# Will this change to a Trainium2 kernel pass its check?

The kernel runs 4 model parts in a row (moonenc, mixerb, ret350, qwenmoe) on the 8 cores of one Trainium2 chip. It is written with Tile and Bass and kept as a source tree under src/, which a build step joins into one file. The check builds it, runs it in the instruction-level simulator with the race detector on, and compares the outputs with a reference. The source before the change passes.

## The change

~~~diff
--- a/src/mixerb/rows.py
+++ b/src/mixerb/rows.py
@@ -1,9 +1,13 @@
 from src.common import norm
 from src.common.types import ALU
 from src.mixerb.config import EPS, FIRST, OWN, WIDTH
-def emit(k, s, t, done, first):
+def emit(k, s, t, y0, ready, done, first):
     nc = k.nc
     xm, mv = t["xm"], k.c["mv"][0:OWN]
+    nc.vector.wait_ge(*ready)
+    nc.vector.tensor_copy(xm[:, 0:FIRST], y0).then_inc(s.dve, 1)
+    first += 1
+    nc.vector.wait_ge(s.dve, first)
     norm.moments(k, s, [xm[:, 0:FIRST], xm[:, 0 : WIDTH - FIRST]], EPS, first)
     nc.vector.tensor_copy(xm[:, FIRST:WIDTH], xm[:, 0 : WIDTH - FIRST]).then_inc(s.dve, 1)
     nc.vector.wait_ge(s.dve, first + 5)
@@ -14,5 +18,5 @@
     bias = t["b_t0"]
     nc.vector.scalar_tensor_tensor(t["hm"], t["part"], mv[:, 3:4], bias, op0=ALU.mult, op1=ALU.add).then_inc(s.dve, 1)
     done[s.pool, 1] = [k.c["mv"], k.c["minus_half"]]
-    done[s.dve, first + 7] = [t["xm"], k.c["stats"], k.c["mv"], t["part"], t["hm"], t["g_t0"], t["b_t0"]]
+    done[s.dve, first + 7] = [t["xm"], k.c["stats"], k.c["mv"], t["part"], t["hm"], t["g_t0"], t["b_t0"], k.arena.pairs[3][:]]
 
--- a/src/moonenc/ffn.py
+++ b/src/moonenc/ffn.py
@@ -1,11 +1,13 @@
 from src.common.consts import pick
-from src.common.types import ACT, ALU
+from src.common.types import ACT
 from src.moonenc.config import FB, NB, OWN, WIDTH
+from src.moonenc.output import seed
 GROUPS = [(0, 5), (5, 9), (9, 13)]
-def emit(k, s, t, w, i, whole, to, done):
+def emit(k, s, n, t, w, i, done):
     nc, a = k.nc, k.arena
     banks = [a.bank(1, 0), a.bank(1, 1), a.bank(2, 0)]
     out = a.bank(3, 0)[:, 0:WIDTH]
+    nc.tensor.wait_ge(n.act, 1)
     for g, (lo, hi) in enumerate(GROUPS):
         ps = banks[g][:, 0 : (hi - lo) * OWN]
         by_block = ps.rearrange("p (m t) -> p m t", t=OWN)
@@ -19,16 +21,14 @@
         nc.scalar.wait_ge(s.pe, g + 1)
         nc.scalar.activation(t["hid"][:, lo:hi, 0:OWN], by_block, ACT.Gelu_apprx_tanh).then_inc(s.act, 1)
     nc.tensor.matmul(out, k.c["ones"][0:1, :], t["b_down"][:, i, :], start=True, stop=False)
+    seed(k, t, out, False)
     for g, (lo, hi) in enumerate(GROUPS):
         nc.tensor.wait_ge(s.act, g + 1)
         for m in range(lo, hi):
             mm = nc.tensor.matmul(out, t["hid"][:, m, :], w["w_down"][:, m, :], start=False, stop=m == FB - 1)
     mm.then_inc(s.pe, 1)
-    nc.vector.wait_ge(s.pe, 4)
-    nc.vector.tensor_tensor(to, out[0:OWN], t["x"], op=ALU.add).then_inc(s.dve, 1)
-    nc.vector.wait_ge(s.dve, 1)
     done[s.pe, 3] = [t["hT"], w["w_up"], t["b_up"], k.c["ident"]]
     done[s.act, 3] = [t["hid"], a.pairs[1][:], a.pairs[2][:]]
-    done[s.pe, 4] = [t["hid"], w["w_down"], t["b_down"], k.c["ones"], *(p[:] for p in a.pairs[1:4])]
-    done[s.dve, 1] = [t["x"], whole, a.pairs[3][:]]
+    done[s.pe, 4] = [t["hid"], t["x"], w["w_down"], t["b_down"], k.c["ones"], k.c["ident32"], *(p[:] for p in a.pairs[1:4])]
+    return out[0:OWN]
 
--- a/src/moonenc/normed.py
+++ b/src/moonenc/normed.py
@@ -1,10 +1,19 @@
 from src.common import norm, transposes, warm
 from src.common.types import ALU
 from src.moonenc.config import EPS, KB, NB, OWN
-def emit(k, s, t, x, gain, done, first=(0, 0, 0), fillers=13, rows=None):
-    nc, a, (pe, dve, pool) = k.nc, k.arena, first
+def emit(k, s, t, x, gain, done, ready=None, first=(0, 0, 0, 0), fillers=13, rows=None):
+    nc, a, (pe, act, dve, pool) = k.nc, k.arena, first
     ps = a.bank16(0, 0)[0:KB, 0 : NB * OWN].rearrange("p (b t) -> p b t", t=OWN)
-    norm.moments(k, s, [x], EPS, dve)
+    if ready:
+        nc.vector.wait_ge(*ready)
+        norm.moments(k, s, [x], EPS, dve)
+        nc.scalar.wait_ge(s.dve, dve + 1)
+        nc.scalar.copy(t["x"], x).then_inc(s.act, 1)
+        nc.vector.wait_ge(s.act, act + 1)
+        x = t["x"]
+        done[s.act, act + 1] = [t["x"]]
+    else:
+        norm.moments(k, s, [x], EPS, dve)
     if rows is not None:
         turned = a.bank16(0, 1)[0:KB, 0 : NB * 4].rearrange("p (b g) -> p b g", g=4)
         transposes.blocks(nc, turned, rows, k.c["ident"], KB, strided=True).then_inc(s.pe, 1)
--- a/src/moonenc/output.py
+++ b/src/moonenc/output.py
@@ -1,20 +1,20 @@
 from src.common import transposes
-from src.common.types import ALU
 from src.moonenc.config import KB, NB, OWN, WIDTH
+def seed(k, t, out, start):
+    k.nc.tensor.matmul(out, k.c["ident32"][0:OWN, :], t["x"], start=start, stop=False)
 def emit(k, s, t, w, done):
     nc, a = k.nc, k.arena
     flip = a.bank16(1, 1)[0:KB, 0 : NB * OWN].rearrange("p (b t) -> p b t", t=OWN)
     out = a.bank(1, 0)[:, 0:WIDTH]
+    seed(k, t, out, True)
     transposes.blocks(nc, flip, w["mix_all"], k.c["ident"], KB, strided=True).then_inc(s.pe, 1)
     nc.vector.wait_ge(s.pe, 1)
     nc.vector.tensor_copy(t["hT"][:, :, 0:OWN], flip).then_inc(s.dve, 1)
     nc.tensor.wait_ge(s.dve, 1)
     for b in range(NB):
-        mm = nc.tensor.matmul(out, t["hT"][:, b, :], w["w_o"][:, b, :], start=b == 0, stop=b == NB - 1)
+        mm = nc.tensor.matmul(out, t["hT"][:, b, :], w["w_o"][:, b, :], start=False, stop=b == NB - 1)
     mm.then_inc(s.pe, 1)
-    nc.vector.wait_ge(s.pe, 2)
-    nc.vector.tensor_tensor(t["x"], out[0:OWN], t["x"], op=ALU.add).then_inc(s.dve, 1)
-    nc.vector.wait_ge(s.dve, 2)
-    done[s.dve, 2] = [t["hT"], t["x"], a.pairs[1][:]]
-    done[s.pe, 2] = [w["mix_all"], t["hT"], w["w_o"], k.c["ident"], a.pairs[1][:]]
+    done[s.dve, 1] = [t["hT"]]
+    done[s.pe, 2] = [w["mix_all"], t["hT"], t["x"], w["w_o"], k.c["ident"], k.c["ident32"], a.pairs[1][:]]
+    return out[0:OWN]
 
--- a/src/moonenc/qkv.py
+++ b/src/moonenc/qkv.py
@@ -1,6 +1,6 @@
 from src.moonenc.config import HEAD, NB, OWN, WIDTH
-def emit(k, s, t, w, done, first=(0, 0)):
-    nc, a, (pe, dve) = k.nc, k.arena, first
+def emit(k, s, t, w, done, first=(0, 0, 0)):
+    nc, a, (pe, act, dve) = k.nc, k.arena, first
     banks = {"w_k": a.bank(1, 0), "w_q": a.bank(1, 1), "w_v": a.bank(2, 0)}
     out = {n: t["qkv"][:, :, HEAD * i : HEAD * i + HEAD] for i, n in enumerate(("w_q", "w_k", "w_v"))}
     for n, ps in banks.items():
@@ -15,7 +15,7 @@
     nc.vector.tensor_copy(out["w_v"], by_head(banks["w_v"])).then_inc(s.dve, 1)
     done[s.pe, pe + 3] = [t["hT"], w["w_q"], w["w_k"], w["w_v"], *(a.pairs[i][:] for i in (1, 2))]
     done[s.dve, dve + 2] = [t["qkv"], a.pairs[1][:], a.pairs[2][:]]
-    done[s.act, 1] = [t["qkv"], a.pairs[1][:]]
+    done[s.act, act + 1] = [t["qkv"], a.pairs[1][:]]
 def by_head(ps):
     return ps[0:OWN, 0:WIDTH].rearrange("p (h e) -> p h e", e=HEAD)
 
--- a/src/moonenc/run.py
+++ b/src/moonenc/run.py
@@ -21,15 +21,15 @@
         attention.emit(k, k.ticks[2], k.ticks[0], t, w, done)
     how = "R (S i) (j e) -> S (j i) (R e)"
     exchange.scatter(k, f"heads{i}", w["mix_all"], t["mix"].rearrange("p c e -> p (c e)"), how, sizes={"i": 16, "j": CHUNKS})
-def rest(k, t, w, i, whole, to, done):
-    output.emit(k, k.ticks[0], t, w, done)
-    normed.emit(k, k.ticks[1], t, t["x"], t["gain"][:, 1, i, :], done)
-    ffn.emit(k, k.ticks[2], t, w, i, whole, to, done)
+def rest(k, t, w, i, done):
+    out = output.emit(k, k.ticks[0], t, w, done)
+    normed.emit(k, k.ticks[1], t, out, t["gain"][:, 1, i, :], done, ready=(k.ticks[0].pe, 2))
+    return ffn.emit(k, k.ticks[2], k.ticks[1], t, w, i, done), (k.ticks[2].pe, 4)
 def layer_to_layer(k, t, w, w_next):
     with ticks.section(k, "encoder") as done:
-        rest(k, t, w, 0, t["x"], t["x"], done)
-        normed.emit(k, k.ticks[0], t, t["x"], t["gain"][:, 0, 1, :], done, first=(2, 2, 0))
-        qkv.emit(k, k.ticks[1], t, w_next, done, first=(1, 5))
+        out, ready = rest(k, t, w, 0, done)
+        normed.emit(k, k.ticks[0], t, out, t["gain"][:, 0, 1, :], done, ready=ready, first=(2, 0, 1, 0))
+        qkv.emit(k, k.ticks[1], t, w_next, done, first=(1, 1, 5))
         early.take(k, [w[n] for n in ("w_o", "w_up", "w_down")] + [w_next[n] for n in ("w_q", "w_k", "w_v")], [t["qkv"]])
     send_heads(k, t, w_next, 1)
     early.look(k, 0, 3, act=True)
--- a/src/schedule.py
+++ b/src/schedule.py
@@ -65,6 +65,8 @@
         moonenc.heads_out(k, me, layers[0], 0)
         ret350_load.fade(k, rt, (0, 1, 2))
         tables.load(k, ACT.Gelu_apprx_tanh)
+        early.look(k, 1)
+        early.look(k, 1, act=True)
         warm.run(k, 12, 3)
         stream.issue(k, nc.sync, l1, after="heads0")
         mixerb_load.small(k, mx)
@@ -81,8 +83,8 @@
         warm.run(k, 10, 3)
         stream.issue(k, nc.sync, lm[7:12], after="heads1")
         with ticks.section(k, "encoder_mixer") as done:
-            moonenc.rest(k, me, layers[1], 1, mx["xm"], mx["xm"][:, 0:416], done)
-            mixerb_rows.emit(k, k.ticks[0], mx, done, first=2)
+            y0, ready = moonenc.rest(k, me, layers[1], 1, done)
+            mixerb_rows.emit(k, k.ticks[0], mx, y0, ready, done, first=1)
             early.take(k, [layers[1][n] for n in ("w_o", "w_up", "w_down")] + [mx["g_t0"], mx["b_t0"]], [mx["hm"]])
         mixerb.send_rows(k, mx)
         ret350_load.pick_rows(k, rt)
~~~

## Review

The change moves residual adds into PSUM matmuls and shifts semaphore counts in moonenc and mixerb rows. How does src/moonenc/run.py order the calls it edits?

~~~text
$ cat -n src/moonenc/run.py | sed -n '1,60p'
1	from src.common import early, exchange, ticks
2	from src.moonenc import attention, ffn, normed, output, qkv, turn
3	from src.moonenc.config import BLOCK, CHUNKS, HEAD
4	def start(k, t, w):
5	    k.nc.vector.memset(t["hT"], 0.0)
6	    k.nc.vector.memset(t["hid"], 0.0)
7	    k.nc.vector.memset(t["qkv"][:, :, 3 * HEAD : BLOCK], 1.0)
8	    with ticks.section(k, "encoder_start") as done:
9	        normed.emit(k, k.ticks[0], t, t["x16"], t["gain"][:, 0, 0, :], done, fillers=4, rows=t["gain_rows"])
10	        qkv.emit(k, k.ticks[1], t, w, done)
11	    send_heads(k, t, w, 0)
12	    k.nc.vector.memset(t["qT"], 0.0)
13	    k.nc.vector.memset(t["kT"], 0.0)
14	    k.nc.vector.tensor_copy(t["x"], t["x16"])
15	def send_heads(k, t, w, i):
16	    how = "R (j i) (S e) -> S (R i) j e"
17	    exchange.scatter(k, f"qkv{i}", w["qkv_all"], t["qkv"].rearrange("p h e -> p (h e)"), how, sizes={"i": 16})
18	def heads_out(k, t, w, i):
19	    with ticks.section(k, "head") as done:
20	        turn.emit(k, k.ticks[0], t, w, done)
21	        attention.emit(k, k.ticks[2], k.ticks[0], t, w, done)
22	    how = "R (S i) (j e) -> S (j i) (R e)"
23	    exchange.scatter(k, f"heads{i}", w["mix_all"], t["mix"].rearrange("p c e -> p (c e)"), how, sizes={"i": 16, "j": CHUNKS})
24	def rest(k, t, w, i, whole, to, done):
25	    output.emit(k, k.ticks[0], t, w, done)
26	    normed.emit(k, k.ticks[1], t, t["x"], t["gain"][:, 1, i, :], done)
27	    ffn.emit(k, k.ticks[2], t, w, i, whole, to, done)
28	def layer_to_layer(k, t, w, w_next):
29	    with ticks.section(k, "encoder") as done:
30	        rest(k, t, w, 0, t["x"], t["x"], done)
31	        normed.emit(k, k.ticks[0], t, t["x"], t["gain"][:, 0, 1, :], done, first=(2, 2, 0))
32	        qkv.emit(k, k.ticks[1], t, w_next, done, first=(1, 5))
33	        early.take(k, [w[n] for n in ("w_o", "w_up", "w_down")] + [w_next[n] for n in ("w_q", "w_k", "w_v")], [t["qkv"]])
34	    send_heads(k, t, w_next, 1)
35	    early.look(k, 0, 3, act=True)
36	    early.look(k, 0, 1, 2)
~~~

The printed lines show rest runs output, normed and ffn on ticks 0, 1 and 2 in one section, then normed again on ticks 0 with offsets. What do the instructions and counts in normed.py look like before the change?

~~~text
$ cat -n src/moonenc/normed.py | sed -n '1,60p'
1	from src.common import norm, transposes, warm
2	from src.common.types import ALU
3	from src.moonenc.config import EPS, KB, NB, OWN
4	def emit(k, s, t, x, gain, done, first=(0, 0, 0), fillers=13, rows=None):
5	    nc, a, (pe, dve, pool) = k.nc, k.arena, first
6	    ps = a.bank16(0, 0)[0:KB, 0 : NB * OWN].rearrange("p (b t) -> p b t", t=OWN)
7	    norm.moments(k, s, [x], EPS, dve)
8	    if rows is not None:
9	        turned = a.bank16(0, 1)[0:KB, 0 : NB * 4].rearrange("p (b g) -> p b g", g=4)
10	        transposes.blocks(nc, turned, rows, k.c["ident"], KB, strided=True).then_inc(s.pe, 1)
11	        pe, dve = pe + 1, dve + 1
12	        nc.vector.wait_ge(s.pe, pe)
13	        nc.vector.tensor_copy(t["gain"].rearrange("p j l b -> p b (j l)"), turned).then_inc(s.dve, 1)
14	        done[s.pe, pe] = [rows]
15	    norm.apply(k, s, x, t["h"], pool + 1)
16	    warm.fill(k, fillers, 2)
17	    nc.tensor.wait_ge(s.dve, dve + 4)
18	    transposes.blocks(nc, ps, t["h"], k.c["ident"], KB, strided=True).then_inc(s.pe, 1)
19	    nc.vector.wait_ge(s.pe, pe + 1)
20	    nc.vector.tensor_tensor(t["hT"][:, :, 0:OWN], ps, gain.unsqueeze(2).to_broadcast([KB, NB, OWN]), op=ALU.mult).then_inc(s.dve, 1)
21	    nc.tensor.wait_ge(s.dve, dve + 5)
22	    done[s.dve, dve + 5] = [x, k.c["stats"], k.c["mv"], t["h"], t["hT"], t["gain"], a.pairs[0][:]]
23	    done[s.pool, pool + 1] = [k.c["mv"], k.c["minus_half"]]
24	    done[s.pe, pe + 1] = [t["h"], k.c["ident"], k.c["zeros"], a.pairs[0][:], a.pairs[2][:]]
~~~

Which files make up src/, and where do norm, the constants and the plans lie?

~~~text
$ wc -l src/*
     1 src/NAME
   206 src/build.py
    44 src/common/arena.py
    25 src/common/columns.py
    28 src/common/consts.py
    18 src/common/early.py
    46 src/common/exchange.py
    28 src/common/fold.py
    37 src/common/norm.py
    14 src/common/split.py
    22 src/common/stream.py
     2 src/common/tables.py
    11 src/common/ticks.py
     7 src/common/transposes.py
    10 src/common/types.py
     9 src/common/warm.py
     8 src/main.py
    93 src/mixerb/channels.py
    14 src/mixerb/config.py
    24 src/mixerb/load.py
    41 src/mixerb/plan.py
    17 src/mixerb/rows.py
    19 src/mixerb/run.py
    35 src/mixerb/tokens.py
    76 src/moonenc/attention.py
    16 src/moonenc/config.py
    33 src/moonenc/ffn.py
    36 src/moonenc/load.py
    24 src/moonenc/normed.py
    19 src/moonenc/output.py
    55 src/moonenc/plan.py
    20 src/moonenc/qkv.py
    36 src/moonenc/run.py
    34 src/moonenc/turn.py
    72 src/qwenmoe/attention.py
    15 src/qwenmoe/config.py
    43 src/qwenmoe/load.py
    28 src/qwenmoe/output.py
    58 src/qwenmoe/plan.py
    59 src/qwenmoe/project.py
    30 src/qwenmoe/rows.py
    27 src/qwenmoe/run.py
    25 src/ret350/config.py
    84 src/ret350/ffn.py
   111 src/ret350/head.py
    74 src/ret350/load.py
    58 src/ret350/mix.py
    95 src/ret350/plan.py
    19 src/ret350/rows.py
    26 src/ret350/run.py
   133 src/schedule.py
  2065 total
~~~

Normed.py hands x to norm.moments. What do norm.moments and norm.apply increment, and on which engines?

~~~text
$ cat -n src/common/norm.py | sed -n '1,37p'
1	from src.common import warm
2	from src.common.types import ALU
3	def moments(k, s, parts, eps, dve):
4	    nc, n, rows = k.nc, len(parts), rows_of(parts[0])
5	    stats, mv = k.c["stats"][rows], k.c["mv"][rows]
6	    for i, part in enumerate(parts):
7	        nc.vector.bn_stats(stats[:, 6 * i : 6 * i + 6], part).then_inc(s.dve, 1)
8	    nc.vector.wait_ge(s.dve, dve + n)
9	    nc.vector.bn_aggr(mv[:, 0:2], stats[:, 0 : 6 * n]).then_inc(s.dve, 1)
10	    nc.vector.wait_ge(s.dve, dve + n + 1)
11	    nc.vector.tensor_scalar(mv[:, 2:3], mv[:, 1:2], eps, None, op0=ALU.add).then_inc(s.dve, 1)
12	    nc.gpsimd.wait_ge(s.dve, dve + n + 2)
13	    power(k, s, mv[:, 3:4], mv[:, 2:3])
14	def apply(k, s, x, h, pool):
15	    mv = k.c["mv"][rows_of(x)]
16	    k.nc.vector.wait_ge(s.pool, pool)
17	    k.nc.vector.tensor_scalar(h, x, mv[:, 0:1], mv[:, 3:4], op0=ALU.subtract, op1=ALU.mult).then_inc(s.dve, 1)
18	def power(k, s, out, x):
19	    half = k.c["minus_half"][rows_of(x), 0 : x.shape[1]]
20	    k.nc.gpsimd.tensor_tensor(out, x, half, op=ALU.pow).then_inc(s.pool, 1)
21	def rows_of(x):
22	    return slice(x.start_partition(), x.start_partition() + x.shape[0])
23	def columns(k, s, ps, squares, col, scale, eps, pe, dve, pool, spare):
24	    nc, n = k.nc, squares[0].shape[1]
25	    total, diag = ps[0:n, n : n + 1], col[0:n, 2 : 2 + n]
26	    for i, sq in enumerate(squares):
27	        mm = nc.tensor.matmul(total, sq, k.c["ones"][:, 0:1], start=i == 0, stop=i == len(squares) - 1)
28	    mm.then_inc(s.pe, 1)
29	    nc.vector.wait_ge(s.pe, pe + 1)
30	    nc.vector.tensor_scalar(col[0:n, 0:1], total, scale, eps, op0=ALU.mult, op1=ALU.add).then_inc(s.dve, 1)
31	    nc.gpsimd.wait_ge(s.dve, dve + 1)
32	    power(k, s, col[0:n, 1:2], col[0:n, 0:1])
33	    nc.vector.wait_ge(s.pool, pool + 1)
34	    nc.vector.tensor_scalar(diag, k.c["ident32"][0:n, 0:n], col[0:n, 1:2], None, op0=ALU.mult).then_inc(s.dve, 1)
35	    warm.fill(k, 4, spare)
36	    nc.tensor.wait_ge(s.dve, dve + 2)
37	    nc.tensor.matmul(ps[:, 0:n], k.c["ones32"][0:n, :], diag, start=True, stop=True).then_inc(s.pe, 1)
~~~

Norm.moments gives three vector steps for one part, four for two, and then one gpsimd step. The change uses k.c ident32 as a matmul operand. What shape and type do ident32 and the other constants have?

~~~text
$ cat -n src/common/consts.py | sed -n '1,28p'
1	from src.common import columns
2	from src.common.types import ALU, BF16, F32
3	def plan():
4	    return [
5	        ("ident", [128, 128], BF16),
6	        ("ones", [128, 128], BF16),
7	        ("zeros", [128, 128], BF16),
8	        ("minus_half", [128, 8], F32),
9	        ("ones32", [64, 128], F32),
10	        ("ident32", [128, 128], F32),
11	        ("stats", [128, 24], F32),
12	        ("mv", [128, 8], F32),
13	        ("first", [128, 2], F32),
14	        ("seen", [1, 2], F32),
15	        *columns.plan(),
16	    ]
17	def build(nc, c):
18	    nc.gpsimd.memset(c["zeros"], 0.0)
19	    nc.gpsimd.memset(c["ones"], 1.0)
20	    nc.gpsimd.memset(c["minus_half"], -0.5)
21	    nc.gpsimd.affine_select(
22	        c["ident"], c["ones"], pattern=[[-1, 128]], compare_op=ALU.is_equal, fill=0.0, base=0, channel_multiplier=1
23	    )
24	def build_late(nc, c):
25	    nc.vector.tensor_copy(c["ident32"], c["ident"])
26	    nc.vector.memset(c["ones32"], 1.0)
27	def pick(c, rows, lo, hi, width):
28	    return c["ident"][0:rows, lo:hi].unsqueeze(2).to_broadcast([rows, hi - lo, width])
~~~

The seed matmul multiplies t x by ident32 into PSUM. In which place do moonenc tiles such as x, hT and hid lie, and with what type?

~~~text
$ cat -n src/moonenc/plan.py | sed -n '1,55p'
1	from src.common import arena
2	from src.common.types import BF16, F32
3	from src.moonenc.config import BLOCK, CHUNKS, FB, FF, HEAD, HEADS, KB, NB, OWN, ROT, TOKENS, WIDTH
4	WEIGHTS = [
5	    ("w_q", [KB, NB, WIDTH], BF16),
6	    ("w_k", [KB, NB, WIDTH], BF16),
7	    ("w_v", [KB, NB, WIDTH], BF16),
8	    ("w_o", [KB, NB, WIDTH], BF16),
9	    ("w_up", [KB, NB, FF], BF16),
10	    ("w_down", [128, FB, WIDTH], BF16),
11	]
12	SMALL = [
13	    ("cos", [128, CHUNKS, ROT // 2], BF16),
14	    ("sin", [128, CHUNKS, ROT // 2], BF16),
15	    ("turn_c", [128, CHUNKS, ROT], BF16),
16	    ("turn_s", [128, CHUNKS, ROT], BF16),
17	    ("gain", [KB, 2, 2, NB], BF16),
18	    ("b_up", [FB, 2, 128], BF16),
19	    ("b_down", [1, 2, WIDTH], BF16),
20	]
21	HAND = [
22	    ("x", [OWN, WIDTH], F32),
23	]
24	WORK = [
25	    ("x16", [OWN, WIDTH], BF16),
26	    ("h", [OWN, WIDTH], BF16),
27	    ("hT", [KB, NB, 128], BF16),
28	    ("qkv", [OWN, HEADS, BLOCK], BF16),
29	    ("t1", [128, CHUNKS, 2, ROT], F32),
30	    ("t2", [128, CHUNKS, 2, ROT], F32),
31	    ("qk", [128, CHUNKS, 2, HEAD], BF16),
32	    ("qT", [128, TOKENS], BF16),
33	    ("kT", [128, TOKENS], BF16),
34	    ("nmax", [128, 8], F32),
35	    ("diag", [128, TOKENS], BF16),
36	    ("pT", [128, CHUNKS, TOKENS], BF16),
37	    ("rsum", [128, 8], F32),
38	    ("mix", [128, CHUNKS, HEAD], BF16),
39	    ("hid", [128, FB, 128], BF16),
40	]
41	LAND = [
42	    ("qkv_all", [128, CHUNKS, BLOCK], BF16),
43	    ("mix_all", [OWN, HEADS * HEAD], BF16),
44	]
45	def place(a):
46	    t = a.pack(arena.SMALL_MOONENC, arena.SMALL_MIXERB, SMALL)
47	    t |= a.pack(arena.HAND, arena.WORK, HAND)
48	    t |= a.pack(arena.WORK, arena.SPARE, WORK)
49	    t["gain_rows"] = a.put("gain_rows", [4, WIDTH], BF16, arena.SPARE + 3072)
50	    layers = []
51	    for i, slot in enumerate((arena.SLOT_A, arena.SLOT_B)):
52	        w = a.pack(slot, slot + 37440, [(f"{n}{i}", s, d) for n, s, d in WEIGHTS])
53	        land = a.pack(arena.LAND + i * 2432, arena.LAND_MIXERB, [(f"{n}{i}", s, d) for n, s, d in LAND])
54	        layers.append({n[:-1]: ap for n, ap in (w | land).items()})
55	    return t, layers
~~~

Open hazards: the overwrite of t x by scalar, the PSUM reads of pairs 1 and 3 against later matmuls, and act counts. What order does ffn.py give its banks?

~~~text
$ cat -n src/moonenc/ffn.py | sed -n '1,33p'
1	from src.common.consts import pick
2	from src.common.types import ACT, ALU
3	from src.moonenc.config import FB, NB, OWN, WIDTH
4	GROUPS = [(0, 5), (5, 9), (9, 13)]
5	def emit(k, s, t, w, i, whole, to, done):
6	    nc, a = k.nc, k.arena
7	    banks = [a.bank(1, 0), a.bank(1, 1), a.bank(2, 0)]
8	    out = a.bank(3, 0)[:, 0:WIDTH]
9	    for g, (lo, hi) in enumerate(GROUPS):
10	        ps = banks[g][:, 0 : (hi - lo) * OWN]
11	        by_block = ps.rearrange("p (m t) -> p m t", t=OWN)
12	        nc.tensor.matmul(by_block, t["b_up"][:, i, :], pick(k.c, FB, lo, hi, OWN), start=True, stop=False, skip_group_check=True)
13	        for m in range(lo, hi):
14	            for b in range(NB):
15	                lhs = w["w_up"][:, b, m * 128 : m * 128 + 128]
16	                cols = ps[:, (m - lo) * OWN : (m - lo) * OWN + OWN]
17	                mm = nc.tensor.matmul(cols, lhs, t["hT"][:, b, 0:OWN], start=False, stop=b == NB - 1, skip_group_check=True)
18	        mm.then_inc(s.pe, 1)
19	        nc.scalar.wait_ge(s.pe, g + 1)
20	        nc.scalar.activation(t["hid"][:, lo:hi, 0:OWN], by_block, ACT.Gelu_apprx_tanh).then_inc(s.act, 1)
21	    nc.tensor.matmul(out, k.c["ones"][0:1, :], t["b_down"][:, i, :], start=True, stop=False)
22	    for g, (lo, hi) in enumerate(GROUPS):
23	        nc.tensor.wait_ge(s.act, g + 1)
24	        for m in range(lo, hi):
25	            mm = nc.tensor.matmul(out, t["hid"][:, m, :], w["w_down"][:, m, :], start=False, stop=m == FB - 1)
26	    mm.then_inc(s.pe, 1)
27	    nc.vector.wait_ge(s.pe, 4)
28	    nc.vector.tensor_tensor(to, out[0:OWN], t["x"], op=ALU.add).then_inc(s.dve, 1)
29	    nc.vector.wait_ge(s.dve, 1)
30	    done[s.pe, 3] = [t["hT"], w["w_up"], t["b_up"], k.c["ident"]]
31	    done[s.act, 3] = [t["hid"], a.pairs[1][:], a.pairs[2][:]]
32	    done[s.pe, 4] = [t["hid"], w["w_down"], t["b_down"], k.c["ones"], *(p[:] for p in a.pairs[1:4])]
33	    done[s.dve, 1] = [t["x"], whole, a.pairs[3][:]]
~~~

The ffn lines use banks (1,0), (1,1), (2,0) and (3,0). Its old add, now removed, waited on pe 4. What act and dve counts does qkv.py increment, now sharing the act semaphore of ticks 1 with the new copy?

~~~text
$ cat -n src/moonenc/qkv.py | sed -n '1,20p'
1	from src.moonenc.config import HEAD, NB, OWN, WIDTH
2	def emit(k, s, t, w, done, first=(0, 0)):
3	    nc, a, (pe, dve) = k.nc, k.arena, first
4	    banks = {"w_k": a.bank(1, 0), "w_q": a.bank(1, 1), "w_v": a.bank(2, 0)}
5	    out = {n: t["qkv"][:, :, HEAD * i : HEAD * i + HEAD] for i, n in enumerate(("w_q", "w_k", "w_v"))}
6	    for n, ps in banks.items():
7	        for b in range(NB):
8	            mm = nc.tensor.matmul(ps[:, 0:WIDTH], t["hT"][:, b, :], w[n][:, b, :], start=b == 0, stop=b == NB - 1)
9	        mm.then_inc(s.pe, 1)
10	    nc.vector.wait_ge(s.pe, pe + 1)
11	    nc.vector.tensor_copy(out["w_k"], by_head(banks["w_k"])).then_inc(s.dve, 1)
12	    nc.scalar.wait_ge(s.pe, pe + 2)
13	    nc.scalar.copy(out["w_q"], by_head(banks["w_q"])).then_inc(s.act, 1)
14	    nc.vector.wait_ge(s.pe, pe + 3)
15	    nc.vector.tensor_copy(out["w_v"], by_head(banks["w_v"])).then_inc(s.dve, 1)
16	    done[s.pe, pe + 3] = [t["hT"], w["w_q"], w["w_k"], w["w_v"], *(a.pairs[i][:] for i in (1, 2))]
17	    done[s.dve, dve + 2] = [t["qkv"], a.pairs[1][:], a.pairs[2][:]]
18	    done[s.act, 1] = [t["qkv"], a.pairs[1][:]]
19	def by_head(ps):
20	    return ps[0:OWN, 0:WIDTH].rearrange("p (h e) -> p h e", e=HEAD)
~~~

The qkv lines increment act once. The mixer side is needed because the new row copy begins there. What counts and memory does mixerb/rows.py use before the change?

~~~text
$ cat -n src/mixerb/rows.py | sed -n '1,17p'
1	from src.common import norm
2	from src.common.types import ALU
3	from src.mixerb.config import EPS, FIRST, OWN, WIDTH
4	def emit(k, s, t, done, first):
5	    nc = k.nc
6	    xm, mv = t["xm"], k.c["mv"][0:OWN]
7	    norm.moments(k, s, [xm[:, 0:FIRST], xm[:, 0 : WIDTH - FIRST]], EPS, first)
8	    nc.vector.tensor_copy(xm[:, FIRST:WIDTH], xm[:, 0 : WIDTH - FIRST]).then_inc(s.dve, 1)
9	    nc.vector.wait_ge(s.dve, first + 5)
10	    gain = t["g_t0"]
11	    nc.vector.scalar_tensor_tensor(t["part"], xm, mv[:, 0:1], gain, op0=ALU.subtract, op1=ALU.mult).then_inc(s.dve, 1)
12	    nc.vector.wait_ge(s.pool, 1)
13	    nc.vector.wait_ge(s.dve, first + 6)
14	    bias = t["b_t0"]
15	    nc.vector.scalar_tensor_tensor(t["hm"], t["part"], mv[:, 3:4], bias, op0=ALU.mult, op1=ALU.add).then_inc(s.dve, 1)
16	    done[s.pool, 1] = [k.c["mv"], k.c["minus_half"]]
17	    done[s.dve, first + 7] = [t["xm"], k.c["stats"], k.c["mv"], t["part"], t["hm"], t["g_t0"], t["b_t0"]]
~~~

The rows lines need first + 5, first + 6 and first + 7, which with 2 after the new copy give 7, 8 and 9. The warm-up matmuls follow the changed sections on the tensor engine. What do run and fill in warm.py write?

~~~text
$ cat -n src/common/warm.py | sed -n '1,9p'
1	def run(k, count, pair, half=1):
2	    with k.tc.tile_critical(name="warm", done={(k.warm, 1): [k.c["zeros"], k.arena.pairs[pair][:]]}):
3	        fill(k, count, pair, half).then_inc(k.warm, 1)
4	def fill(k, count, pair, half=1):
5	    moving = k.c["zeros"].unsqueeze(1).to_broadcast([128, 4, 128])
6	    out = k.arena.bank(pair, half).rearrange("p (a b) -> p a b", a=4)
7	    for i in range(count):
8	        mm = k.nc.tensor.matmul(out, k.c["zeros"], moving, start=True, stop=True)
9	    return mm
~~~

Warm writes half 1 of a pair. Since output.py owns the seed and its transposes, what orders the accesses to hT and to both banks there before the change?

~~~text
$ cat -n src/moonenc/output.py | sed -n '1,19p'
1	from src.common import transposes
2	from src.common.types import ALU
3	from src.moonenc.config import KB, NB, OWN, WIDTH
4	def emit(k, s, t, w, done):
5	    nc, a = k.nc, k.arena
6	    flip = a.bank16(1, 1)[0:KB, 0 : NB * OWN].rearrange("p (b t) -> p b t", t=OWN)
7	    out = a.bank(1, 0)[:, 0:WIDTH]
8	    transposes.blocks(nc, flip, w["mix_all"], k.c["ident"], KB, strided=True).then_inc(s.pe, 1)
9	    nc.vector.wait_ge(s.pe, 1)
10	    nc.vector.tensor_copy(t["hT"][:, :, 0:OWN], flip).then_inc(s.dve, 1)
11	    nc.tensor.wait_ge(s.dve, 1)
12	    for b in range(NB):
13	        mm = nc.tensor.matmul(out, t["hT"][:, b, :], w["w_o"][:, b, :], start=b == 0, stop=b == NB - 1)
14	    mm.then_inc(s.pe, 1)
15	    nc.vector.wait_ge(s.pe, 2)
16	    nc.vector.tensor_tensor(t["x"], out[0:OWN], t["x"], op=ALU.add).then_inc(s.dve, 1)
17	    nc.vector.wait_ge(s.dve, 2)
18	    done[s.dve, 2] = [t["hT"], t["x"], a.pairs[1][:]]
19	    done[s.pe, 2] = [w["mix_all"], t["hT"], w["w_o"], k.c["ident"], a.pairs[1][:]]
~~~

Output.py showed the old waits. Which values do OWN, WIDTH, NB and KB have in moonenc?

~~~text
$ grep -rnE = src/moonenc/config.py
1:TOKENS = 640
2:WIDTH = 416
3:HEADS = 8
4:HEAD = 52
5:ROT = 32
6:BLOCK = 160
7:FF = 1664
8:EPS = 1e-05
9:SCALE = 0.138675049
10:OWN = 80
11:KB = 104
12:NB = 4
13:FB = 13
14:CHUNKS = 5
15:SEGMENTS = [(0, 32, 128), (32, 32, 384), (64, 16, 0)]
16:SPLIT = {}
~~~

The config showed an OWN of 80 and WIDTH of 416. Does the changed kernel pass its check?

## Verdict

1. The residual adds become F32 seed matmuls. normed.py takes moments from PSUM and the scalar engine copies that PSUM to x; rows.py copies PSUM to xm.
2. Overwrite of x: old waits were on pe 2 and pe 4. The vector engine still waits for those (ready), bn_stats follows, and scalar waits for dve + 1, so each seed has finished. Apply waits for act + 1; ffn's seed has n.act >= 1.
3. Banks (1,0) and (3,0): scalar's read precedes apply, and normed.py line 21 holds the tensor engine for dve + 5 before ffn or qkv write again. Pair 3 is listed at pe 4, before the later reads, but the warm matmuls use half 1 anyway. rows.py lists pair 3.
4. Counts: ticks 0 dve is 1 + 5 = 6 in the encoder section; in the mixer section first is 1 + 1 = 2, ending at 2 + 7 = 9. Ticks 1 act reaches 1, then 2 in qkv, both on scalar, the second after the tensor wait.
5. Weighs most: the F32 seed in a BF16 group. Shapes are 80 by 128 and 80 by 416, and each group has one start. No line read closes the mixing of types; it stays open and is weighed as likely harmless.

Forecast: passes.

## The check

~~~text
tile_stack_moonenc_mixerb_ret350_qwenmoe.py: 49 modules, 1924 lines
Relative error of output 0 in the simulator: 4.235e-03
Relative error of output 1 in the simulator: 5.064e-03
Relative error of output 2 in the simulator: 7.294e-03
Relative error of output 3 in the simulator: 8.003e-03
1 passed
~~~

## What the pass rests on

The check printed 1 passed, with the largest relative error 8.003e-03 on output 3. What does the check report if the scalar copy in normed.py loses its wait for dve + 1?

The scalar engine's wait for dve + 1 in src/moonenc/normed.py is its link in the section to pe 2 or pe 4: the vector engine passes ready before bn_stats, and bn_stats raises dve. Among other things it guards the read of the PSUM sum while matmuls of output.py or ffn.py still add to it, and the overwrite of t x while the seed matmul still reads it. Without it nothing orders scalar.copy with either of them in the body, so the race detector should report a RaceCondition.

~~~diff
--- a/src/moonenc/normed.py
+++ b/src/moonenc/normed.py
@@ -7,7 +7,6 @@
     if ready:
         nc.vector.wait_ge(*ready)
         norm.moments(k, s, [x], EPS, dve)
-        nc.scalar.wait_ge(s.dve, dve + 1)
         nc.scalar.copy(t["x"], x).then_inc(s.act, 1)
         nc.vector.wait_ge(s.act, act + 1)
         x = t["x"]
~~~

It should be a data race: a RaceCondition in the first encoder section, between the scalar copy in src/moonenc/normed.py and a tensor-engine matmul, likely on pair 1 or on t x.

~~~text
tile_stack_moonenc_mixerb_ret350_qwenmoe.py: 49 modules, 1923 lines
E   concourse.bass_interp.WorkerRaceCondition: Worker process crashed during simulation: 1 (exit code 1), 2 (exit code 1), 3 (exit code 1), 4 (exit code 1), 5 (exit code 1), 6 (exit code 1), 7 (exit code 1), 8 (exit code 1)
E   Worker 1 raised bass_rust.RaceCondition: Single-core race (core 0)
E   READ(timed_kernel/x_113) without proper synchronization with prior op WRITE(timed_kernel/x_113) which is Activation instruction #35, but this READ is only synchronized with Activation instructions through #34.
E   Prior Instruction I-736 : ACT TensorCopy wait:S[Activation_88]>=6 out=[dt.float32@timed_kernel/x_113_set:[[416, 80], [1, 416]]] in=[dt.float32@pair1_set:[[1024, 80], [1, 416]]]  update:S[act1]++1 layer=timed_kernel
E   Current Instruction I-716 :  PE Matmult wait:S[Activation_88]>=6 out=[dt.float32@pair1_set:[[1024, 128], [1, 416]]] in=[dt.float32@timed_kernel/x_113_set:[[416, 80], [1, 416]], dt.float32@timed_kernel/ident32_99_set:[[128, 80], [1, 128]]] start_tensor_calc=True stop_tensor_calc=False tile_size=(128, 128) tile_position=(0, 0)  layer=timed_kernel
E   Prior WRITE AP: PhysicalAccessPattern(ap=[[416, 80], [1, 416]], offset=0, dtype=dt.float32, dynamic_ap_info=None, memref='timed_kernel/x_113', memsetref='timed_kernel/x_113_set', shape_register=None, bass_ap=None)
E   Current READ AP: PhysicalAccessPattern(ap=[[416, 80], [1, 416]], offset=0, dtype=dt.float32, dynamic_ap_info=None, memref='timed_kernel/x_113', memsetref='timed_kernel/x_113_set', shape_register=None, bass_ap=None)
E   Shadow view of prior WRITE:112
E   Shadow view of current READ:112
E   Prior Instruction Traceback:
E     File "test_sim_stack_moonenc_mixerb_ret350_qwenmoe.py", line 1161, in test_tile_stack_moonenc_mixerb_ret350_qwenmoe
E       _rtest()
E     File "test_sim_stack_moonenc_mixerb_ret350_qwenmoe.py", line 867, in test_tile_stack_moonenc_mixerb_ret350_qwenmoe
E       _ret = tile_stack_moonenc_mixerb_ret350_qwenmoe_kernel(tc, ins, outs)
E     File "src/main.py:8, in tile_stack_moonenc_mixerb_ret350_qwenmoe_kernel
E       schedule__run(tc, ins, outs)
E     File "src/schedule.py:74, in schedule__run
E       moonenc_run__layer_to_layer(k, me, *layers)
E     File "src/moonenc/run.py:30, in moonenc_run__layer_to_layer
E       out, ready = moonenc_run__rest(k, t, w, 0, done)
E     File "src/moonenc/run.py:26, in moonenc_run__rest
E       moonenc_normed__emit(k, k.ticks[1], t, out, t["gain"][:, 1, i, :], done, ready=(k.ticks[0].pe, 2))
E     File "src/moonenc/normed.py:10, in moonenc_normed__emit
E       nc.scalar.copy(t["x"], x).then_inc(s.act, 1)
E   Current Instruction Traceback:
E     File "test_sim_stack_moonenc_mixerb_ret350_qwenmoe.py", line 1161, in test_tile_stack_moonenc_mixerb_ret350_qwenmoe
E       _rtest()
E     File "test_sim_stack_moonenc_mixerb_ret350_qwenmoe.py", line 867, in test_tile_stack_moonenc_mixerb_ret350_qwenmoe
E       _ret = tile_stack_moonenc_mixerb_ret350_qwenmoe_kernel(tc, ins, outs)
E     File "src/main.py:8, in tile_stack_moonenc_mixerb_ret350_qwenmoe_kernel
E       schedule__run(tc, ins, outs)
E     File "src/schedule.py:74, in schedule__run
E       moonenc_run__layer_to_layer(k, me, *layers)
E     File "src/moonenc/run.py:30, in moonenc_run__layer_to_layer
E       out, ready = moonenc_run__rest(k, t, w, 0, done)
E     File "src/moonenc/run.py:25, in moonenc_run__rest
E       out = moonenc_output__emit(k, k.ticks[0], t, w, done)
E     File "src/moonenc/output.py:9, in moonenc_output__emit
E       moonenc_output__seed(k, t, out, True)
E     File "src/moonenc/output.py:4, in moonenc_output__seed
E       k.nc.tensor.matmul(out, k.c["ident32"][0:moonenc_config__OWN, :], t["x"], start=start, stop=False)
E   caused by RuntimeError: in instruction I-716: OpDebugInfo(OpDebugInfoData { op_name: None, tensorizer_id: None, filename: Some("tile_stack_moonenc_mixerb_ret350_qwenmoe.py"), lineno: Some(719), bass_funcname: Some("moonenc_output__seed"), kernel_name: Some("test_tile_stack_moonenc_mixerb_ret350_qwenmoe:timed_kernel"), 
E   (The other workers' errors are in this exception's `raised`, and on stderr.)
1 failed
~~~

## Why

In the changed src/moonenc/normed.py the vector engine waits for ready, which is pe 2 of output.py or pe 4 of ffn.py, before bn_stats raises dve. The scalar engine waits for dve + 1 and then copies the PSUM sum over x, so the seed matmul that reads x has finished. With that wait removed, the check reported a RaceCondition on x in layer_to_layer, between the scalar copy (normed.py:10) and the seed matmul (output.py:4). That run does not isolate the copy's PSUM read, the n.act wait in ffn.py or the second normed call.

In both versions that passed, each write of a new residual sum into x came behind a wait that led back to the matmuls producing that sum; the version whose scalar copy lost that link failed.

Read before the verdict: src/moonenc/run.py:1-60, src/moonenc/normed.py:1-60, src/common/norm.py:1-37, src/common/consts.py:1-28, src/moonenc/plan.py:1-55, src/moonenc/ffn.py:1-33, src/moonenc/qkv.py:1-20, src/mixerb/rows.py:1-17, src/common/warm.py:1-9, src/moonenc/output.py:1-19.
